# Will this change to a Trainium2 kernel pass its check?

The kernel runs 3 model parts in a row (loftr, citri, dsdec) on the 8 cores of one Trainium2 chip. It is written with Tile and Bass and kept as a source tree under src/, which a build step joins into one file. The check builds it, runs it in the instruction-level simulator with the race detector on, and compares the outputs with a reference. The source before the change passes.

## The change

~~~diff
--- a/src/dsdec/query.py
+++ b/src/dsdec/query.py
@@ -4,7 +4,7 @@
 from src.common.gemm import product
 def project(k, n):
     nc, a = k.nc, k.a
-    q, r, kv = a.f32(1)[:, 0:96], a.f32(2)[0:64, 0:96], a.f32(3)[0:48, 0:72]
+    q, r = a.f32(1)[:, 0:96], a.f32(2)[0:64, 0:96]
     nc.scalar.wait_ge(k.dve, n.dve)
     nc.scalar.activation(out=a.x3q[:], in_=a.x3[:], func=AF.Square).then_inc(k.act, 1)
     stream.wait(nc.tensor, k, WQ)
@@ -19,8 +19,6 @@
     product(k, a.f32(5)[:, 0:48], ((a.ones10[:], a.x3q[:, b, :]) for b in range(8))).then_inc(k.pe, 1)
     product(k, a.f32(0)[0:48, 0:1], ((a.x3q[:, b, :], a.ones10[:, 0:1]) for b in range(8))).then_inc(k.pe, 1)
     heads(r, 128, 64)
-    nc.tensor.wait_ge(k.small.latent, 16)
-    product(k, kv, ((a.x3[:, i % 8, :], a.wkv[:, i, :]) for i in range(16))).then_inc(k.pe, 1)
     for i, (out, src, m) in enumerate(((a.r3[:], a.f32(5)[:, 0:48], 128), (a.r3c[:], a.f32(0)[0:48, 0:1], 48))):
         nc.scalar.wait_ge(k.pe, n.pe + i + 2)
         nc.scalar.activation(out=out, in_=src, func=AF.Ln, bias=a.eps[:m, 1:2]).then_inc(k.act, 1)
@@ -30,12 +28,8 @@
     for pe, (out, src, m) in ((1, (a.qn, q, 128)), (4, (a.qr, r, 64))):
         nc.vector.wait_ge(k.pe, n.pe + pe)
         nc.vector.tensor_tensor(out[:], src.rearrange("p (h t) -> p h t", h=2), spread(a.r3[0:m, :], 1, 2), OP.mult).then_inc(k.dve, 1)
-    return n._replace(pe=n.pe + 5, act=n.act + 5, dve=n.dve + 2)
-def latents(k, n, pe, act, mark):
-    k.nc.scalar.wait_ge(k.act, act)
-    k.nc.scalar.wait_ge(k.pe, pe)
-    k.nc.scalar.activation(out=k.a.kvs[:], in_=k.a.f32(3)[0:48, 0:72], func=AF.Copy, scale=k.a.r3c[:, 0:1]).then_inc(mark, 1)
-def absorb(k, n, q, mark):
+    return n._replace(pe=n.pe + 4, act=n.act + 5, dve=n.dve + 2)
+def absorb(k, n, q, mark, kvs):
     nc, a = k.nc, k.a
     nc.tensor.wait_ge(k.act, q.act)
     nc.tensor.wait_ge(k.dve, q.dve - 1)
@@ -44,14 +38,20 @@
             at = (2 * c + h) * 48
             ins = nc.tensor.matmul(a.f32(5)[:, at:at + 48], a.wukT[:, h, c * 128:c * 128 + 128], a.qn[:, h, :], start=True, stop=True)
     ins.then_inc(k.pe, 1)
+    nc.tensor.wait_ge(k.small.latent, 16)
+    kv = a.f32(3)[0:48, 0:72]
+    product(k, kv, ((a.x3[:, i % 8, :], a.wkv[:, i, :]) for i in range(16))).then_inc(k.pe, 1)
     nc.tensor.wait_ge(k.dve, q.dve)
     nc.tensor.matmul(a.f32(0)[0:64, 0:96], a.turn[:], a.qr[:].rearrange("p h t -> p (h t)"), start=True, stop=True).then_inc(k.pe, 1)
     nc.scalar.wait_ge(k.pe, n.pe + 1)
     qs = a.qs[:].rearrange("p s i b -> p i s b")
     nc.scalar.copy(qs[:, 0:8], a.f32(5)[:, 0:384].rearrange("p (i s b) -> p i s b", i=8, s=8)).then_inc(mark, 1)
-    nc.vector.wait_ge(k.pe, n.pe + 2)
+    nc.scalar.wait_ge(k.act, q.act)
+    nc.scalar.wait_ge(k.pe, n.pe + 2)
+    nc.scalar.activation(out=a.kvs[:], in_=kv, func=AF.Copy, scale=a.r3c[:, 0:1]).then_inc(kvs, 1)
+    nc.vector.wait_ge(k.pe, n.pe + 3)
     nc.vector.tensor_copy(qs[0:64, 8:10], a.f32(0)[0:64, 0:96].rearrange("p (i s b) -> p i s b", i=2, s=8)).then_inc(mark, 1)
-    return n._replace(pe=n.pe + 2)
+    return n._replace(pe=n.pe + 3)
 def scatter(k):
     exchange.broadcast(k.tc, (k.a.kvall[:], k.a.kvs[:], dict(rearrange="R (S b) c -> S b R c")),
                        (k.a.qall[:].rearrange("p r i b -> p r (i b)"), k.a.qs[:].rearrange("p s i b -> p (s i b)"), dict(rearrange="R p (S f) -> S p R f")))
--- a/src/schedule.py
+++ b/src/schedule.py
@@ -122,14 +122,14 @@
         n = w = down.own(k, n, range(5, 8))
         n = gate.forward(k, n)
         n = q = query3.project(k, n)
+        n = query3.absorb(k, n, q, k.mark.qs, k.mark.kvs)
+        k.nc.tensor.wait_ge(k.mark.qs, 2)
+        k.nc.tensor.wait_ge(k.mark.kvs, 1)
         n = h = down.scaled(k, n, w.pe)
-        query3.latents(k, n, q.pe, q.act, k.mark.kvs)
         n = down.received(k, n)
-        n = query3.absorb(k, n, q, k.mark.qs)
-        k.nc.tensor.wait_ge(k.mark.qs, 2)
         n = cache.rotary(k, n, (1, 2, 3))
         n = g = down.gated(k, n, h.act)
-        consts.warm(k, 6, 10)
+        consts.warm(k, 4, 10)
         n = cache.latents(k, n, 3, ((4, 0, 0), (5, 7, 0), (4, 0, 1)))
         n = out2.turn(k, n, g.dve, k.mark.y1r)
         consts.warm(k, 1, 14)
~~~

## Review

The diff moves the latent product and the kvs activation into absorb, and moves absorb and its waits before down.scaled in src/schedule.py. This look reads the schedule around that hunk: what stands before and after the moved calls, and which counts do down.scaled, down.received and down.gated receive?

~~~text
$ cat -n src/schedule.py | sed -n '85,160p'
85	        n = norm2.run(k, n, c, fill)
86	        k.nc.vector.wait_ge(k.dve, n.dve)
87	        k.nc.vector.nop().then_inc(k.mark.h3, 1)
88	        k.nc.scalar.wait_ge(k.act, n.act)
89	        k.nc.scalar.nop().then_inc(k.mark.y0r, 1)
90	        close(k, n, "dense")
91	    k.tc.no_sync_barrier()
92	    return n, pe[3], two
93	def half(k, n, pe, two):
94	    with section(k, "pair", "01237", plan2.PAIR, ("gate", 3, "e2s psend", "45")):
95	        n = vectors.pad(k, n, k.a.wgate)
96	        dve = n.dve
97	        n = cache.copied(k, n, 2, two, pe)
98	        n = up.run(k, n, True, dve)
99	        n = vectors.gains(k, n, k.a.wq3, 0, 384, stream.landed(k, plan3.WQ))
100	        before = n.act
101	        stream.behind(k, 2)
102	        stream.run(k, plan3.LAT[3], [load3.cache(k, 3), load3.cache(k, 4), load3.rotary(k), load2.excite(k)])
103	        load3.latent(k)
104	        n = up.run(k, n, False, free=[before - 3 + b for b in range(4)], between=down.rows(k, n, before))
105	        n = n._replace(pe=n.pe + 1)
106	        n = gate.sums(k, n, k.mark.gate)
107	        m, act = n, n.act
108	        n = down.partial(k, n, range(1), act)
109	        n = gate.squeeze(k, n, k.mark.gate)
110	        n = vectors.gains(k, n, k.a.wkv, 0, 72, (k.small.latent, 16))
111	        n = down.partial(k, n, range(1, 8), act)
112	        close(k, n, "pair")
113	    return n
114	def third(k, n):
115	    a = k.a
116	    with section(k, "gate", "01234567", plan3.GATE, ("kvs", 1, "kvs"), ("qs", 2, "qs y1r")):
117	        stream.behind(k, 3)
118	        stream.run(k, plan3.LAT[5], load3.third(k))
119	        n = down.own(k, n, range(5))
120	        t = cache.turn_keys(k, n, 5)
121	        n = gate.excite(k, t, lambda n: cache.copy_keys(k, n, 5, t.pe))
122	        n = w = down.own(k, n, range(5, 8))
123	        n = gate.forward(k, n)
124	        n = q = query3.project(k, n)
125	        n = h = down.scaled(k, n, w.pe)
126	        query3.latents(k, n, q.pe, q.act, k.mark.kvs)
127	        n = down.received(k, n)
128	        n = query3.absorb(k, n, q, k.mark.qs)
129	        k.nc.tensor.wait_ge(k.mark.qs, 2)
130	        n = cache.rotary(k, n, (1, 2, 3))
131	        n = g = down.gated(k, n, h.act)
132	        consts.warm(k, 6, 10)
133	        n = cache.latents(k, n, 3, ((4, 0, 0), (5, 7, 0), (4, 0, 1)))
134	        n = out2.turn(k, n, g.dve, k.mark.y1r)
135	        consts.warm(k, 1, 14)
136	        close(k, n, "gate")
137	    return n
138	def fourth(k, n):
139	    with section(k, "attend", "01234567", plan3.ATTEND, ("mixs", 1, "mixs")):
140	        stream.behind(k, 4)
141	        stream.run(k, plan3.WUV + 3, load3.fourth(k))
142	        t = latent.turn(k, n)
143	        n = p = scores.pack(k, t)
144	        n = final.blank(k, n)
145	        n = vectors.pad(k, n, k.a.wupg)
146	        n = g = latent.gains(k, n, t.pe)
147	        k.nc.tensor.wait_ge(k.act, p.act)
148	        k.nc.tensor.wait_ge(k.dve, p.dve)
149	        n = scores.past(k, n, 0, range(2))
150	        n = key = latent.sums(k, n)
151	        n = u = scores.past(k, n, 0, range(2, 5))
152	        n = weights.maximum(k, n, 0, u.pe)
153	        n = scores.new(k, n, key.dve)
154	        n = b = weights.bias(k, n, 0)
155	        n = e = weights.powers(k, n, 0, b.dve)
156	        n = v = scores.past(k, n, 1, range(5))
157	        consts.warm(k, 7, 16)
158	        n = f = weights.factors(k, n, 0, e.act)
159	        n = c = weights.turn(k, n, 0, f.dve)
160	        n = weights.maximum(k, n, 1, v.pe)
~~~

Lines 124 to 131 show down.scaled given w.pe, down.received given n, and down.gated given h.act. This look, from those names, opens src/citri/down.py: which banks do these calls use, and on which counts do they wait?

~~~text
$ cat -n src/citri/down.py | sed -n '1,80p'
1	from src.citri.config import NEXT, SUM, VEC
2	from src.citri.pair import HALF
3	from src.citri.plan import WDOWN
4	from src.common import stream
5	from src.common.gemm import block, product
6	from src.common.ops import AF, OP
7	W, BANK = 14, 5
8	def begin(k, n):
9	    a = k.a
10	    k.nc.gpsimd.memset(a.pat[:, 0:6], 1.0).then_inc(k.pool, 1)
11	    k.nc.gpsimd.memset(a.pat[:, 6:7], 128.0).then_inc(k.pool, 1)
12	    k.nc.gpsimd.memset(a.pat[:, 7:14], 0.0).then_inc(k.pool, 1)
13	    return n._replace(pool=n.pool + 3)
14	def bias(k):
15	    k.nc.sync.dma_start(out=k.a.brow[0:1, 0:2, :].rearrange("o i c -> o (i c)"), in_=k.ins["citri_b_down0"].rearrange("(o c) -> o c", o=1)).then_inc(k.small.bdown, 16)
16	def rows(k, n, act):
17	    nc, a = k.nc, k.a
18	    out = [a.f32(BANK)[:, o * W:o * W + W] for o in range(8)]
19	    def piece(i):
20	        nc.tensor.wait_ge(k.act, act + i + 1)
21	        for o in range(8):
22	            ins = nc.tensor.matmul(out[o], block(a.wdown, i, o), a.hid2[:, i, :, NEXT.start:SUM + 1:2], start=False, stop=i == 7, skip_group_check=True)
23	        return ins
24	    def between(o):
25	        if o == 0:
26	            stream.wait(nc.tensor, k, WDOWN)
27	            nc.tensor.wait_ge(k.small.bdown, 16)
28	            nc.tensor.wait_ge(k.act, act)
29	            for i in range(8):
30	                nc.tensor.matmul(out[i], a.brow[:, i // 4, i % 4 * 128:i % 4 * 128 + 128], a.pat[:], start=i == 0, stop=False, skip_group_check=True)
31	        elif o > 1:
32	            piece(o - 2)
33	        if o == 7:
34	            piece(6)
35	            piece(7).then_inc(k.pe, 1)
36	    return between
37	def partial(k, n, blocks, act):
38	    nc, a = k.nc, k.a
39	    for i, o in enumerate(blocks):
40	        out = a.f32(o % 4)[:, 0:128]
41	        if o >= 4:
42	            nc.tensor.wait_ge(k.act, act + o - 3)
43	        product(k, out, ((block(a.wdown, i, o), a.hid2[:, i, 1, 0:128]) for i in range(8))).then_inc(k.pe, 1)
44	        at = VEC["b_down"] + o
45	        nc.scalar.wait_ge(k.pe, n.pe + i + 1)
46	        nc.scalar.activation(out=a.psend[:, o, :], in_=out, func=AF.Identity, bias=a.vc2[:, at:at + 1]).then_inc(k.act, 1)
47	    return n._replace(pe=n.pe + len(blocks), act=n.act + len(blocks))
48	def own(k, n, blocks):
49	    for o in blocks:
50	        ins = product(k, k.a.f32(6 + o // 4)[:, o % 4 * 128:o % 4 * 128 + 128], ((block(k.a.wdown, i, o), k.a.hid2[:, i, 0, 0:128]) for i in range(8)))
51	        if o % 4 == 3:
52	            ins.then_inc(k.pe, 1)
53	            n = n._replace(pe=n.pe + 1)
54	    return n
55	def scaled(k, n, pe):
56	    for o in range(8):
57	        k.nc.scalar.wait_ge(k.pe, pe - 1 + o // 4)
58	        k.nc.scalar.mul(k.a.yT[:, o, :], k.a.f32(6 + o // 4)[:, o % 4 * 128:o % 4 * 128 + 128], k.a.gl[:, 2, o:o + 1]).then_inc(k.act, 1)
59	    return n._replace(act=n.act + 8)
60	def received(k, n):
61	    a = k.a
62	    k.nc.vector.wait_ge(k.pair.parts, HALF)
63	    for o in range(8):
64	        k.nc.vector.scalar_tensor_tensor(a.y1T[:, o, :], a.precv[:, o, :], a.gl[:, 2, o:o + 1], a.y0o[:, o % 4, :], OP.mult, OP.add).then_inc(k.dve, 1)
65	    return n._replace(dve=n.dve + 8)
66	def gated(k, n, act):
67	    nc, a = k.nc, k.a
68	    nc.vector.wait_ge(k.act, act)
69	    nc.vector.wait_ge(k.dve, n.dve)
70	    for h in range(2):
71	        s = slice(4 * h, 4 * h + 4)
72	        nc.vector.tensor_tensor(a.y1T[:, s, :], a.y1T[:, s, :], a.yT[:, s, :], OP.add).then_inc(k.dve, 1)
73	    return n._replace(dve=n.dve + 2)
~~~

Lines 55 to 58 show down.scaled has the ScalarE read banks 6 and 7 (f32(6 + o // 4)); the absorb that stood after it now stands before. The diff changes warm from 6 to 4. This look reads src/common/consts.py: what does the second argument of warm name, and does warm wait for anything?

~~~text
$ cat -n src/common/consts.py | sed -n '1,50p'
1	import math
2	import concourse.bass as bass
3	import numpy as np
4	from src.common import transposes
5	from src.common.ops import AF, OP
6	from src.loftr.config import EPS, EPS_MIX, ROWS, SMALL
7	def fixed(k, n):
8	    nc, a = k.nc, k.a
9	    for t, v in ((a.ones5[:], 1 / 512), (a.brow[:], 0.0), (a.e0[:], 0.0)):
10	        nc.vector.memset(t, v).then_inc(k.dve, 1)
11	    nc.vector.wait_ge(k.dve, n.dve + 3)
12	    for t, v in ((a.e0[0:1, :], 1.0), *((a.eps[:, i:i + 1], v) for i, v in enumerate((EPS, EPS_MIX, EPS_MIX * SMALL, math.log(SMALL))))):
13	        nc.vector.memset(t, v).then_inc(k.dve, 1)
14	    nc.gpsimd.memset(a.ident[:], 0.0).then_inc(k.pool, 1)
15	    nc.gpsimd.wait_ge(k.pool, n.pool + 1)
16	    nc.gpsimd.affine_select(out=a.ident[:], in_=a.ident[:], compare_op=OP.not_equal, fill=1.0, base=0, pattern=[[-1, 128]], channel_multiplier=1).then_inc(k.pool, 1)
17	    return n._replace(dve=n.dve + 8, pool=n.pool + 2)
18	def means(k, n):
19	    for t, v in ((k.a.ones10[:], 1 / 1024), (k.a.ones11[:], 1 / 2048)):
20	        k.nc.vector.memset(t, v).then_inc(k.dve, 1)
21	    return n._replace(dve=n.dve + 2)
22	def warm(k, bank, count):
23	    for i in range(count):
24	        k.nc.tensor.matmul(k.a.f32(bank)[:, 0:128], k.a.ones5[:], k.a.ones5[:], start=True, stop=True)
25	def edges(k, engine, pid):
26	    table = np.ones((8, 128, 4), np.float32)
27	    own = np.zeros(256, np.float32)
28	    for first, count, before, after in ROWS:
29	        own[first + before:first + count - after] = 1
30	    table[:, :, 0], table[:, :, 1] = own[:128], own[128:]
31	    table[0, :, 2] = 0
32	    table[7, :, 3] = 0
33	    masks = k.nc.inline_tensor(table, name="masks")
34	    engine.dma_start(out=k.a.edge[:], in_=masks[bass.ds(pid, 1), :, :].rearrange("o p f -> (o p) f")).then_inc(k.small.edge, 16)
35	def rows(engine, sem, tile, vectors):
36	    at = 0
37	    for v in vectors:
38	        flat = v.rearrange("(r c) -> r c", c=128) if len(v.shape) == 1 else v.rearrange("j (b c) -> (j b) c", c=128)
39	        engine.dma_start(out=tile[at:at + flat.shape[0], :], in_=flat).then_inc(sem, 16)
40	        at += flat.shape[0]
41	def turn(k, n, rows, count, bank, out):
42	    nc, a = k.nc, k.a
43	    transposes.turn(k, bank, ((rows[0:count, :], 0),)).then_inc(k.pe, 1)
44	    nc.scalar.wait_ge(k.pe, n.pe + 1)
45	    nc.scalar.activation(out=out, in_=a.bf(bank)[:, 0:count], func=AF.Copy).then_inc(k.act, 1)
46	    return n._replace(pe=n.pe + 1, act=n.act + 1)
~~~

The lines of src/citri/down.py place the reads of down.scaled in banks 6 and 7, and lines 130 to 134 of src/schedule.py run cache.rotary and cache.latents with (5, 7, 0) after it. This look, from those calls, asks where these functions and out2.turn are defined and imported.

~~~text
$ grep -rnE 'def (rotary|latents|turn|turn_keys|copy_keys|forward|excite|close|section|product|warm|broadcast|scatter)\(|^(from|import) .*(cache|out2|query3|gate)\b|mark\.(kvs|qs)|"kvs"|f32\(4\)' src
src/citri/gate.py:22:    out = a.f32(4)[:, 0:1]
src/citri/gate.py:29:def excite(k, n, more):
src/citri/gate.py:42:        ins = nc.tensor.matmul(a.f32(4)[:, o:o + 1], a.wex[:, o * 128:o * 128 + 128], a.sqb[:], start=True, stop=True)
src/citri/gate.py:45:    nc.vector.tensor_tensor(a.gl[:, 1, :], a.f32(4)[:, 0:8], a.vc2[:, VEC["b_ex"]:VEC["b_ex"] + 8], OP.add).then_inc(k.dve, 1)
src/citri/gate.py:52:def forward(k, n):
src/citri/load.py:7:def excite(k):
src/citri/out.py:1:def turn(k, n, dve, mark):
src/schedule.py:1:from src.citri import conv, down, gate, pair, up
src/schedule.py:4:from src.citri import out as out2
src/schedule.py:9:from src.dsdec import cache, context, final, latent, scores, vectors, weights
src/schedule.py:15:from src.dsdec import query as query3
src/schedule.py:116:    with section(k, "gate", "01234567", plan3.GATE, ("kvs", 1, "kvs"), ("qs", 2, "qs y1r")):
src/schedule.py:126:        query3.latents(k, n, q.pe, q.act, k.mark.kvs)
src/schedule.py:128:        n = query3.absorb(k, n, q, k.mark.qs)
src/schedule.py:129:        k.nc.tensor.wait_ge(k.mark.qs, 2)
src/common/arena.py:38:    ("kvs", [48, 72], BF), ("kvall", [6, 8, 72], BF), ("latn", [6, 512], BF), ("lsq", [128, 24], BF), ("newg", [128, 4, 6], F32), ("lrs", [128, 6], F32), ("krt", [64, 6], BF),
src/common/sections.py:2:def section(k, name, banks, names, *ready):
src/common/sections.py:7:def close(k, n, name):
src/common/gemm.py:1:def product(k, out, pieces, start=True, stop=True, shared=False):
src/common/consts.py:22:def warm(k, bank, count):
src/common/consts.py:41:def turn(k, n, rows, count, bank, out):
src/common/transposes.py:1:def turn(k, bank, pieces):
src/common/exchange.py:3:def broadcast(tc, *moves):
src/loftr/out.py:5:def turn(k, n):
src/dsdec/latent.py:5:def turn(k, n):
src/dsdec/down.py:10:        ins = product(k, a.f32(4)[:, i * 48:i * 48 + 48], ((block(a.wdown3, 3 * r + o, i)[0:p], a.hidall[0:p, r, o * 48:o * 48 + 48]) for r, o, p in rows))
src/dsdec/down.py:13:    nc.vector.tensor_copy(a.fs[:], a.f32(4)[:, 0:96]).then_inc(k.dve, 1)
src/dsdec/query.py:34:def latents(k, n, pe, act, mark):
src/dsdec/query.py:55:def scatter(k):
src/dsdec/vectors.py:12:def turn(k, n):
src/dsdec/weights.py:13:def turn(k, n, t, dve):
src/dsdec/cache.py:4:def turn_keys(k, n, bank):
src/dsdec/cache.py:8:def copy_keys(k, n, bank, pe):
src/dsdec/cache.py:30:def latents(k, n, first, banks):
src/dsdec/cache.py:33:def rotary(k, n, banks):
src/dsdec/load.py:9:def rotary(k):
src/dsdec/oproj.py:10:        ins = product(k, a.f32(4)[:, i * 48:i * 48 + 48], ((block(a.wo3, h, i), a.mixall[:, :, h * 6:h * 6 + 6]) for h in range(16)))
src/dsdec/oproj.py:13:    nc.vector.tensor_copy(a.os[:].rearrange("p i t -> p (i t)"), a.f32(4)[:, 0:96]).then_inc(mark, 1)
~~~

Lines 22 to 24 show that warm writes columns 0 to 127 of f32(bank) on the TensorE without a wait, and the grep puts gate.excite in bank 4 and cache.rotary and cache.latents in src/dsdec/cache.py. This look asks which banks those write after the moved reads, and behind which waits.

~~~text
$ cat -n src/dsdec/cache.py | sed -n '1,60p'
1	from src.common import stream
2	from src.dsdec.plan import LAT, ROT, WUK
3	from src.common import transposes
4	def turn_keys(k, n, bank):
5	    stream.wait(k.nc.tensor, k, WUK)
6	    transposes.turn(k, bank, ((k.a.wuk[:, c, h, :], h * 512 + c * 128) for h in range(2) for c in range(4))).then_inc(k.pe, 1)
7	    return n._replace(pe=n.pe + 1)
8	def copy_keys(k, n, bank, pe):
9	    k.nc.vector.wait_ge(k.pe, pe)
10	    k.nc.vector.tensor_copy(k.a.wukT[:].rearrange("p h c -> p (h c)"), k.a.bf(bank)).then_inc(k.dve, 1)
11	    return n._replace(dve=n.dve + 1)
12	def turned(k, n, first, banks):
13	    for i, (*pair, act, dve) in enumerate(banks):
14	        for h in range(2):
15	            k.nc.tensor.wait_ge(*((k.dve, dve) if h else (k.act, act)))
16	            if h == 0:
17	                stream.wait(k.nc.tensor, k, LAT[first + i])
18	            cols = [slice(128 * (2 * h + c), 128 * (2 * h + c) + 128) for c in range(2)]
19	            transposes.turn(k, pair[h], ((k.a.lat[first + i][:, j, cols[c]], c * 512 + j * 128) for c in range(2) for j in range(4))).then_inc(k.pe, 1)
20	    return n._replace(pe=n.pe + 2 * len(banks))
21	def copied(k, n, first, banks, pe, alone=False):
22	    nc = k.nc
23	    act, dve = (nc.scalar, nc.scalar.copy, k.act), (nc.vector, nc.vector.tensor_copy, k.dve)
24	    for i, (*pair, _, _) in enumerate(banks):
25	        for h, (engine, copy, sem) in enumerate((dve if alone else act, dve)):
26	            engine.wait_ge(k.pe, pe + 2 * i + h + 1)
27	            copy(k.a.latT[first + i][:, 2 * h:2 * h + 2, :].rearrange("p c s -> p (c s)"), k.a.bf(pair[h])).then_inc(sem, 1)
28	    m = len(banks)
29	    return n._replace(act=n.act + (0 if alone else m), dve=n.dve + (2 * m if alone else m))
30	def latents(k, n, first, banks):
31	    banks = [(x, y, n.act + left, n.dve + left) for x, y, left in banks]
32	    return copied(k, turned(k, n, first, banks), first, banks, n.pe)
33	def rotary(k, n, banks):
34	    nc, a = k.nc, k.a
35	    stream.wait(nc.tensor, k, ROT)
36	    for i in range(3):
37	        bank = a.bf(banks[i])
38	        transposes.turn(k, banks[i], ((a.rot[:, 2 * i + b, j, :], b * 512 + j * 128) for b in range(2) for j in range(4))).then_inc(k.pe, 1)
39	        engine, copy, sem = ((nc.scalar, nc.scalar.copy, k.act) if i == 1 else (nc.vector, nc.vector.tensor_copy, k.dve))
40	        engine.wait_ge(k.pe, n.pe + i + 1)
41	        copy(a.rotT[:, 2 * i:2 * i + 2, :].rearrange("p b s -> p (b s)"), bank[0:64, :]).then_inc(sem, 1)
42	    return n._replace(pe=n.pe + 3, act=n.act + 1, dve=n.dve + 2)
~~~

Line 15 shows the TensorE waits on k.act n.act before the first write of bank 4 by cache.latents, which comes before bank 7, and line 131 of the schedule passes gated's counts. New waits on mark.kvs need their owner: this look reads src/common/sections.py, from section and close. What does a ready triple do, and are marks cleared there?

~~~text
$ cat -n src/common/sections.py | sed -n '1,40p'
1	CLOSERS = 4
2	def section(k, name, banks, names, *ready):
3	    done = {(getattr(k.fin, name), CLOSERS): k.a.pick(names, banks)} | {(getattr(k.mark, m), value): k.a.pick(*what) for m, value, *what in ready}
4	    return k.tc.tile_critical(name=name, done=done)
5	def solo(k, mark, *tensors):
6	    return k.tc.tile_critical(name=mark, done={(getattr(k.mark, mark), 1): list(tensors)})
7	def close(k, n, name):
8	    for engine, sem, count in ((k.nc.tensor, k.pe, n.pe), (k.nc.scalar, k.act, n.act), (k.nc.vector, k.dve, n.dve), (k.nc.gpsimd, k.pool, n.pool)):
9	        engine.wait_ge(sem, count)
10	        engine.nop().then_inc(getattr(k.fin, name), 1)
~~~

The memory side is open: the latent product now reads x3 and wkv while the ScalarE may write qs. From those tile names in the diff, this look asks where x3, wkv, qs, qn, qr, r3c and kvs are placed, listed in sections and used.

~~~text
$ grep -rnE '"qs"|"x3"|"wkv"|"kvs"|\b(x3|wkv|kvs|qs|r3c|qn|qr)\b' src
src/citri/gate.py:56:    out = a.x3[:].rearrange("p b (r c) -> p b r c", r=8)
src/citri/plan.py:3:    "ones10 vc2 diag wdown wsq vr3 vc3 csb cs turn ub mu2 c2 c2q rs3 pat qs qpad whose "
src/citri/plan.py:6:    "brow pat y0o gb2 h3 h3p hid2 vc2 wup wdown wsq ysb wgate latT2 vc3 wq3 lat3 lat4 rot wkv wex "
src/schedule.py:110:        n = vectors.gains(k, n, k.a.wkv, 0, 72, (k.small.latent, 16))
src/schedule.py:116:    with section(k, "gate", "01234567", plan3.GATE, ("kvs", 1, "kvs"), ("qs", 2, "qs y1r")):
src/schedule.py:126:        query3.latents(k, n, q.pe, q.act, k.mark.kvs)
src/schedule.py:128:        n = query3.absorb(k, n, q, k.mark.qs)
src/schedule.py:129:        k.nc.tensor.wait_ge(k.mark.qs, 2)
src/common/arena.py:36:    ("x3f", [128, 8, 48], F32), ("x3", [128, 8, 48], BF), ("x3q", [128, 8, 48], BF), ("r3", [128, 48], F32), ("r3c", [48, 1], F32),
src/common/arena.py:37:    ("qn", [128, 2, 48], BF), ("qr", [64, 2, 48], BF), ("qs", [128, 8, 10, 6], BF), ("qall", [128, 8, 10, 6], BF), ("qpad", [128, 5, 6, 32], BF),
src/common/arena.py:38:    ("kvs", [48, 72], BF), ("kvall", [6, 8, 72], BF), ("latn", [6, 512], BF), ("lsq", [128, 24], BF), ("newg", [128, 4, 6], F32), ("lrs", [128, 6], F32), ("krt", [64, 6], BF),
src/common/arena.py:61:       ("wkv", [128, 16, 72], BF), ("wuk", [128, 4, 2, 128], BF), ("wukT", [128, 2, 512], BF)]
src/common/kernel.py:10:MARKS = "begun keep0 keep1 norm3 state gate kvs qs mixs os hid3 pair y0 y0r y1r h3 parts rows1 y1 out0 out1 out2 out3"
src/dsdec/query.py:9:    nc.scalar.activation(out=a.x3q[:], in_=a.x3[:], func=AF.Square).then_inc(k.act, 1)
src/dsdec/query.py:15:            ins = product(k, out[:, h * 48:h * 48 + 48], ((a.wq3[:, i, c], a.x3[:, i % 8, :], *ready[i]) for i in range(16)))
src/dsdec/query.py:23:    product(k, kv, ((a.x3[:, i % 8, :], a.wkv[:, i, :]) for i in range(16))).then_inc(k.pe, 1)
src/dsdec/query.py:24:    for i, (out, src, m) in enumerate(((a.r3[:], a.f32(5)[:, 0:48], 128), (a.r3c[:], a.f32(0)[0:48, 0:1], 48))):
src/dsdec/query.py:30:    for pe, (out, src, m) in ((1, (a.qn, q, 128)), (4, (a.qr, r, 64))):
src/dsdec/query.py:37:    k.nc.scalar.activation(out=k.a.kvs[:], in_=k.a.f32(3)[0:48, 0:72], func=AF.Copy, scale=k.a.r3c[:, 0:1]).then_inc(mark, 1)
src/dsdec/query.py:45:            ins = nc.tensor.matmul(a.f32(5)[:, at:at + 48], a.wukT[:, h, c * 128:c * 128 + 128], a.qn[:, h, :], start=True, stop=True)
src/dsdec/query.py:48:    nc.tensor.matmul(a.f32(0)[0:64, 0:96], a.turn[:], a.qr[:].rearrange("p h t -> p (h t)"), start=True, stop=True).then_inc(k.pe, 1)
src/dsdec/query.py:50:    qs = a.qs[:].rearrange("p s i b -> p i s b")
src/dsdec/query.py:51:    nc.scalar.copy(qs[:, 0:8], a.f32(5)[:, 0:384].rearrange("p (i s b) -> p i s b", i=8, s=8)).then_inc(mark, 1)
src/dsdec/query.py:53:    nc.vector.tensor_copy(qs[0:64, 8:10], a.f32(0)[0:64, 0:96].rearrange("p (i s b) -> p i s b", i=2, s=8)).then_inc(mark, 1)
src/dsdec/query.py:56:    exchange.broadcast(k.tc, (k.a.kvall[:], k.a.kvs[:], dict(rearrange="R (S b) c -> S b R c")),
src/dsdec/query.py:57:                       (k.a.qall[:].rearrange("p r i b -> p r (i b)"), k.a.qs[:].rearrange("p s i b -> p (s i b)"), dict(rearrange="R p (S f) -> S p R f")))
src/dsdec/mlp.py:11:        nc.vector.tensor_tensor(a.xn[:, h, :], a.x3[:], o[:, h, :], OP.add).then_inc(k.dve, 1)
src/dsdec/plan.py:3:    "ident ones5 eps e2r sq sqb vc2 gl wex wuk x3f x3 x3q r3 r3c ones10 wq3 wkv qn qr turn wukT rot rotT lat3 lat4 lat5 latT3 latT4 latT5 wuv0 wuv1 wuv2 wdown hid2 precv yT y0o y1T "
src/dsdec/plan.py:13:    "ones5 oall x3 xn xnq vc3 xg2 ones11 eps r4 wgate wupg wdown3 gt ut tt "
src/dsdec/vectors.py:29:    for t in (a.qs[:], a.qpad[:]):
src/dsdec/load.py:14:    k.nc.sync.dma_start(out=k.a.wkv[:], in_=k.ins["dsdec_w_kv"].rearrange("(b p) c -> p b c", p=128)).then_inc(k.small.latent, 16)
~~~

The sections lines show a ready triple maps a mark value to picked tiles and that no mark is cleared there; the grep puts x3, qs, kvs and wkv in src/common/arena.py lines 36 to 61. This look, from those lines, asks where they lie: may qs or kvs share bytes with x3 or wkv, and what does pick mean?

~~~text
$ cat -n src/common/arena.py | sed -n '26,105p'
26	]
27	KEEP = [("y0c", [128, 4, 182], BF), ("y0o", [128, 4, 128], BF), ("y0r", [128, 2, 512], BF)]
28	ACT2 = [
29	    ("ub", [128, 8, 128], BF), ("c2", [128, 8, 128], BF), ("c2q", [128, 8, 128], BF), ("mu2", [128, 128], F32), ("rs3", [128, 128], F32),
30	    ("h3", [128, 8, 129], BF), ("gb2", [128, 8], F32), ("h3p", [128, 8, 129], BF),
31	    ("hid2", [128, 8, 2, 132], BF), ("pat", [128, 14], BF), ("precv", [128, 8, 128], BF), ("yT", [128, 8, 128], BF), ("ysb", [128, 8], BF),
32	    ("e2s", [128, 121], BF), ("e2r", [128, 8, 121], BF), ("sq", [128, 4], F32), ("sqb", [128, 1], BF), ("gl", [128, 3, 8], F32),
33	    ("y1T", [128, 8, 128], BF), ("y1r", [128, 1024], BF),
34	]
35	ACT3 = [
36	    ("x3f", [128, 8, 48], F32), ("x3", [128, 8, 48], BF), ("x3q", [128, 8, 48], BF), ("r3", [128, 48], F32), ("r3c", [48, 1], F32),
37	    ("qn", [128, 2, 48], BF), ("qr", [64, 2, 48], BF), ("qs", [128, 8, 10, 6], BF), ("qall", [128, 8, 10, 6], BF), ("qpad", [128, 5, 6, 32], BF),
38	    ("kvs", [48, 72], BF), ("kvall", [6, 8, 72], BF), ("latn", [6, 512], BF), ("lsq", [128, 24], BF), ("newg", [128, 4, 6], F32), ("lrs", [128, 6], F32), ("krt", [64, 6], BF),
39	    ("newT", [128, 5, 6], BF), ("P", [96, 2, 512], BF), ("smx", [96, 2, 6], F32), ("sown", [96, 2, 3], F32), ("snew", [96, 2], F32), ("dg", [96, 2, 96], BF), ("PT", [128, 2, 4, 96], BF), ("pn", [96, 2, 6], BF), ("PTn", [6, 2, 96], BF), ("ctxT", [128, 4, 96], BF),
40	    ("y2T", [128, 16, 48], BF), *((f"y2r{q}", [48, 512], BF) for q in range(4)), ("rotT", [64, 6, 512], BF),
41	]
42	PSEND = [("psend", [128, 8, 128], BF)]
43	ACT3B = [
44	    ("mixs", [128, 16, 6], BF), ("mixall", [128, 8, 96], BF), ("os", [128, 2, 48], BF), ("oall", [128, 8, 96], BF),
45	    ("xn", [128, 16, 48], F32), ("xnq", [128, 16, 48], BF), ("xg2", [128, 16, 48], BF), ("r4", [128, 48], F32),
46	    ("gt", [128, 3, 48], F32), ("tt", [128, 3, 48], F32), ("ut", [128, 3, 48], F32), ("hid3", [128, 3, 48], BF), ("fs", [128, 96], BF),
47	]
48	W1 = [("wk", [128, 4, 512], BF), ("wv", [128, 4, 512], BF), ("wq", [128, 4, 512], BF), ("wo", [128, 4, 512], BF)]
49	W1B = [("wdown", [128, 8, 1024], BF)]
50	W1C = [("wupg", [128, 16, 384], BF)]
51	W2 = [("wmup", [128, 4, 1024], BF), ("wmdown", [128, 8, 512], BF)]
52	W2B = [("wgate", [128, 16, 384], BF), ("hidall", [128, 8, 144], BF), ("fall", [128, 8, 96], BF)]
53	W3 = [("wup", [128, 8, 1024], BF)]
54	W3B = [(f"wuv{b}", [128, 2048], BF) for b in range(4)]
55	W4 = [(f"latT{b}", [128, 4, 512], BF) for b in range(3)]
56	DIAG = [("diag", [128, 8, 11, 128], BF)]
57	DIAGB = [*((f"latT{b}", [128, 4, 512], BF) for b in range(3, 6)), ("wo3", [128, 16, 256], BF)]
58	LATE = [("wdown3", [128, 24, 256], BF)]
59	OWN = [("wq3", [128, 16, 384], BF), ("wsq", [128, 8, 128], BF), ("wex", [128, 1024], BF), *((f"lat{b}", [128, 4, 512], BF) for b in range(6)),
60	       ("rot", [128, 6, 4, 64], BF),
61	       ("wkv", [128, 16, 72], BF), ("wuk", [128, 4, 2, 128], BF), ("wukT", [128, 2, 512], BF)]
62	def plan():
63	    spots, marks = {}, {}
64	    def put(mark, base, items, room=None):
65	        got, end = lay(base, *items)
66	        assert room is None or end <= base + room, (mark, end - base, room)
67	        spots.update(got)
68	        marks[mark] = end
69	        return end
70	    a = put("const", BASE, CONST)
71	    b = max(put("act1", a, ACT1), put("act3", a, ACT3))
72	    c = put("keep", b, KEEP)
73	    d = put("act2", c, ACT2)
74	    put("psend", spots["c2"][0], PSEND, 2048)
75	    put("act3b", c, ACT3B, 12832)
76	    e = put("w1", d, W1)
77	    put("w1b", d, W1B, e - d)
78	    put("w1c", d, W1C, e - d)
79	    f = put("w2", e, W2)
80	    put("w2b", e, W2B, f - e)
81	    h = put("w3", f, W3)
82	    put("w3b", f, W3B, h - f)
83	    f = put("w4", h, W4)
84	    g = put("diag", f, DIAG)
85	    put("diagb", f, DIAGB, g - f)
86	    put("own", g, OWN)
87	    put("late", g, LATE, 12288)
88	    return spots, marks
89	class Arena:
90	    def __init__(self, nc):
91	        spots, marks = plan()
92	        0 and print({k: v - BASE for k, v in marks.items()}, "room", END - BASE)
93	        self.slab = nc.alloc_sbuf_tensor("slab", [128, (END - BASE) // 2 - 64], BF)
94	        for name, (offset, shape, dtype) in spots.items():
95	            setattr(self, name, nc.alloc_sbuf_tensor_at(name, shape, dtype, offset=offset))
96	        self.lat, self.latT, self.wuv = ([getattr(self, f"{name}{b}") for b in range(count)] for name, count in (("lat", 6), ("latT", 6), ("wuv", 4)))
97	        self.y2r = [getattr(self, f"y2r{q}") for q in range(4)]
98	        self.bank = [nc.alloc_psum_tensor(f"bank{i}", [128, 512], F32) for i in range(BANKS)]
99	    def pick(self, names, banks=""):
100	        return [getattr(self, n)[:] for n in names.split()] + [self.bank[int(b)][:] for b in banks]
101	    def f32(self, i):
102	        return self.bank[i][:]
103	    def bf(self, i):
104	        return self.bank[i][:].bitcast(BF)
~~~

The waits in the changed functions are open. This look opens src/dsdec/query.py before the change, named in the diff: which banks, waits and counts do project and absorb use, and does anything read bank 4 there?

~~~text
$ cat -n src/dsdec/query.py | sed -n '1,58p'
1	from src.common import exchange, stream
2	from src.common.ops import AF, OP, spread
3	from src.dsdec.plan import WQ
4	from src.common.gemm import product
5	def project(k, n):
6	    nc, a = k.nc, k.a
7	    q, r, kv = a.f32(1)[:, 0:96], a.f32(2)[0:64, 0:96], a.f32(3)[0:48, 0:72]
8	    nc.scalar.wait_ge(k.dve, n.dve)
9	    nc.scalar.activation(out=a.x3q[:], in_=a.x3[:], func=AF.Square).then_inc(k.act, 1)
10	    stream.wait(nc.tensor, k, WQ)
11	    def heads(out, at, m):
12	        for h in range(2):
13	            c = slice(h * 192 + at, h * 192 + at + m)
14	            ready = [[(k.dve, n.dve - 1 + i // 4)] if i in (0, 4) else [] for i in range(16)]
15	            ins = product(k, out[:, h * 48:h * 48 + 48], ((a.wq3[:, i, c], a.x3[:, i % 8, :], *ready[i]) for i in range(16)))
16	        ins.then_inc(k.pe, 1)
17	    heads(q, 0, 128)
18	    nc.tensor.wait_ge(k.act, n.act + 1)
19	    product(k, a.f32(5)[:, 0:48], ((a.ones10[:], a.x3q[:, b, :]) for b in range(8))).then_inc(k.pe, 1)
20	    product(k, a.f32(0)[0:48, 0:1], ((a.x3q[:, b, :], a.ones10[:, 0:1]) for b in range(8))).then_inc(k.pe, 1)
21	    heads(r, 128, 64)
22	    nc.tensor.wait_ge(k.small.latent, 16)
23	    product(k, kv, ((a.x3[:, i % 8, :], a.wkv[:, i, :]) for i in range(16))).then_inc(k.pe, 1)
24	    for i, (out, src, m) in enumerate(((a.r3[:], a.f32(5)[:, 0:48], 128), (a.r3c[:], a.f32(0)[0:48, 0:1], 48))):
25	        nc.scalar.wait_ge(k.pe, n.pe + i + 2)
26	        nc.scalar.activation(out=out, in_=src, func=AF.Ln, bias=a.eps[:m, 1:2]).then_inc(k.act, 1)
27	        nc.scalar.wait_ge(k.act, n.act + 2 * i + 2)
28	        nc.scalar.activation(out=out, in_=out, func=AF.Exp, scale=-0.5).then_inc(k.act, 1)
29	    nc.vector.wait_ge(k.act, n.act + 3)
30	    for pe, (out, src, m) in ((1, (a.qn, q, 128)), (4, (a.qr, r, 64))):
31	        nc.vector.wait_ge(k.pe, n.pe + pe)
32	        nc.vector.tensor_tensor(out[:], src.rearrange("p (h t) -> p h t", h=2), spread(a.r3[0:m, :], 1, 2), OP.mult).then_inc(k.dve, 1)
33	    return n._replace(pe=n.pe + 5, act=n.act + 5, dve=n.dve + 2)
34	def latents(k, n, pe, act, mark):
35	    k.nc.scalar.wait_ge(k.act, act)
36	    k.nc.scalar.wait_ge(k.pe, pe)
37	    k.nc.scalar.activation(out=k.a.kvs[:], in_=k.a.f32(3)[0:48, 0:72], func=AF.Copy, scale=k.a.r3c[:, 0:1]).then_inc(mark, 1)
38	def absorb(k, n, q, mark):
39	    nc, a = k.nc, k.a
40	    nc.tensor.wait_ge(k.act, q.act)
41	    nc.tensor.wait_ge(k.dve, q.dve - 1)
42	    for c in range(4):
43	        for h in range(2):
44	            at = (2 * c + h) * 48
45	            ins = nc.tensor.matmul(a.f32(5)[:, at:at + 48], a.wukT[:, h, c * 128:c * 128 + 128], a.qn[:, h, :], start=True, stop=True)
46	    ins.then_inc(k.pe, 1)
47	    nc.tensor.wait_ge(k.dve, q.dve)
48	    nc.tensor.matmul(a.f32(0)[0:64, 0:96], a.turn[:], a.qr[:].rearrange("p h t -> p (h t)"), start=True, stop=True).then_inc(k.pe, 1)
49	    nc.scalar.wait_ge(k.pe, n.pe + 1)
50	    qs = a.qs[:].rearrange("p s i b -> p i s b")
51	    nc.scalar.copy(qs[:, 0:8], a.f32(5)[:, 0:384].rearrange("p (i s b) -> p i s b", i=8, s=8)).then_inc(mark, 1)
52	    nc.vector.wait_ge(k.pe, n.pe + 2)
53	    nc.vector.tensor_copy(qs[0:64, 8:10], a.f32(0)[0:64, 0:96].rearrange("p (i s b) -> p i s b", i=2, s=8)).then_inc(mark, 1)
54	    return n._replace(pe=n.pe + 2)
55	def scatter(k):
56	    exchange.broadcast(k.tc, (k.a.kvall[:], k.a.kvs[:], dict(rearrange="R (S b) c -> S b R c")),
57	                       (k.a.qall[:].rearrange("p r i b -> p r (i b)"), k.a.qs[:].rearrange("p s i b -> p (s i b)"), dict(rearrange="R p (S f) -> S p R f")))
~~~

src/common/arena.py lines 35 to 41 and 61 place qs and kvs in ACT3 beside x3 in one laid list and wkv in OWN; lines 99 to 100 show pick returns tiles and banks; query.py lines 5 to 57 mention no bank 4. Bank 4 before warm stays open: who reads it, and on which count, in src/citri/gate.py?

~~~text
$ cat -n src/citri/gate.py | sed -n '8,70p'
8	def sums(k, n, mark):
9	    nc, a = k.nc, k.a
10	    y = a.f32(BANK)[:, 0:8 * W].rearrange("p (b j c) -> p b j c", b=8, j=2)
11	    nc.gpsimd.wait_ge(k.pool, n.pool)
12	    nc.gpsimd.tensor_copy(a.e2s[:, X].rearrange("p (b c) -> p b c", b=4), a.y0o[:, :, NEXT]).then_inc(mark, 1)
13	    nc.vector.wait_ge(k.pe, n.pe)
14	    with nc.allow_low_precision(reason="sums of all positions as operands of PE"):
15	        nc.vector.tensor_reduce(a.ysb[:], y[:, :, :, 6], AX.X, OP.add).then_inc(k.dve, 1)
16	    nc.vector.tensor_copy(a.e2s[:, ROWS].rearrange("p (b j c) -> p b j c", b=8, j=2), y[:, :, :, 0:6]).then_inc(mark, 1)
17	    return n._replace(dve=n.dve + 1)
18	def squeeze(k, n, mark):
19	    nc, a = k.nc, k.a
20	    stream.wait(nc.tensor, k, WSQ)
21	    nc.tensor.wait_ge(k.dve, n.dve)
22	    out = a.f32(4)[:, 0:1]
23	    product(k, out, ((a.wsq[:, i, :], a.ysb[:, i:i + 1]) for i in range(8))).then_inc(k.pe, 1)
24	    nc.vector.wait_ge(k.pe, n.pe + 1)
25	    nc.vector.tensor_copy(a.e2s[:, SQ:SQ + 1], out).then_inc(mark, 1)
26	    return n._replace(pe=n.pe + 1)
27	def gather(k):
28	    exchange.broadcast(k.tc, (k.a.e2r[:], k.a.e2s[:], exchange.GATHER))
29	def excite(k, n, more):
30	    nc, a = k.nc, k.a
31	    nc.vector.tensor_reduce(a.sq[:, 0:1], a.e2r[:, :, SQ], AX.X, OP.add).then_inc(k.dve, 1)
32	    nc.scalar.wait_ge(k.dve, n.dve + 1)
33	    nc.scalar.activation(out=a.sqb[:], in_=a.sq[:, 0:1], func=AF.Relu, scale=1 / 1024, bias=a.vc2[:, VEC["b_sq"]:VEC["b_sq"] + 1]).then_inc(k.act, 1)
34	    parts = a.e2r[:, :, ROWS].rearrange("p (q h) (b j c) -> p h j b q c", h=2, b=8, j=2)
35	    for h in range(2):
36	        out = a.x3f[:].rearrange("p b (q h c) -> p h b q c", q=4, h=2)[:, h]
37	        nc.vector.tensor_tensor(out, parts[:, h, 0], parts[:, 1 - h, 1], OP.add).then_inc(k.dve, 1)
38	    n, act = more(n._replace(act=n.act + 1, dve=n.dve + 3)), n.act + 1
39	    stream.wait(nc.tensor, k, WEX)
40	    nc.tensor.wait_ge(k.act, act)
41	    for o in range(8):
42	        ins = nc.tensor.matmul(a.f32(4)[:, o:o + 1], a.wex[:, o * 128:o * 128 + 128], a.sqb[:], start=True, stop=True)
43	    ins.then_inc(k.pe, 1)
44	    nc.vector.wait_ge(k.pe, n.pe + 1)
45	    nc.vector.tensor_tensor(a.gl[:, 1, :], a.f32(4)[:, 0:8], a.vc2[:, VEC["b_ex"]:VEC["b_ex"] + 8], OP.add).then_inc(k.dve, 1)
46	    nc.scalar.wait_ge(k.dve, n.dve + 1)
47	    nc.scalar.activation(out=a.gl[:, 1, :], in_=a.gl[:, 1, :], func=AF.Tanh, scale=0.5).then_inc(k.act, 1)
48	    nc.scalar.preload_act_table_set("natural_log_exp_and_others")
49	    nc.vector.wait_ge(k.act, n.act + 1)
50	    nc.vector.scalar_tensor_tensor(a.gl[:, 2, :], a.gl[:, 1, :], 1.0, a.gl[:, 0, :], OP.add, OP.mult).then_inc(k.dve, 1)
51	    return n._replace(pe=n.pe + 1, act=n.act + 1, dve=n.dve + 2)
52	def forward(k, n):
53	    nc, a = k.nc, k.a
54	    x = a.e2r[:, :, X].rearrange("p r (b c) -> p b r c", b=4)
55	    t = a.x3f[:].rearrange("p b (r c) -> p b r c", r=8)
56	    out = a.x3[:].rearrange("p b (r c) -> p b r c", r=8)
57	    nc.vector.wait_ge(k.dve, n.dve)
58	    nc.vector.tensor_tensor(a.x3f[:], a.x3f[:], spread(a.gl[:, 2, :], 2, 48), OP.mult).then_inc(k.dve, 1)
59	    nc.vector.wait_ge(k.dve, n.dve + 1)
60	    for h in range(2):
61	        nc.vector.tensor_tensor(out[:, 4 * h:4 * h + 4], t[:, 4 * h:4 * h + 4], x, OP.add).then_inc(k.dve, 1)
62	    return n._replace(dve=n.dve + 3)
~~~

Bank 4 is read by the VectorE at gate.py line 45, counted in dve, then forward adds 3; query.py lines 14 and 15 put the TensorE behind n.dve, before warm. Still open from schedule line 134: which banks does out2.turn write after the moved calls, and which tile does it write in relation to mark.y1r?

~~~text
$ cat -n src/citri/out.py | sed -n '1,30p'
1	def turn(k, n, dve, mark):
2	    nc, a = k.nc, k.a
3	    for b in range(8):
4	        nc.tensor.wait_ge(k.dve, dve - 1 + b // 4)
5	        ins = nc.tensor.transpose(a.bf(6)[:, b * 128:b * 128 + 128], a.y1T[:, b, :], a.ident[:])
6	    ins.then_inc(k.pe, 1)
7	    nc.scalar.wait_ge(k.pe, n.pe + 1)
8	    nc.scalar.copy(a.y1r[:], a.bf(6)).then_inc(mark, 1)
9	    return n._replace(pe=n.pe + 1)
10	def places(k, every):
11	    return [[(every[96 + 116 * r:212 + 116 * r, :], k.a.y1r[0:116, :]), (every[12 * r:12 * r + 12, :], k.a.y1r[116:128, :])] for r in range(8)]
~~~

out.py lines 4 and 5 write bank 6 behind dve - 1, so behind gated and its wait on h.act. It copies to y1r at mark.y1r. Still open from sections.py lines 3 and 5: does anything clear mark.kvs, mark.qs, or small.latent, and who uses y1r afterwards?

~~~text
$ grep -rnE 'y1r|getattr\(|solo\(|small\.latent|scatter\(|clear|absorb\(|query3\.|MARKS|, ones5|ones5\[|parts, ?|pair\.parts' src
src/citri/down.py:62:    k.nc.vector.wait_ge(k.pair.parts, HALF)
src/citri/out.py:8:    nc.scalar.copy(a.y1r[:], a.bf(6)).then_inc(mark, 1)
src/citri/out.py:11:    return [[(every[96 + 116 * r:212 + 116 * r, :], k.a.y1r[0:116, :]), (every[12 * r:12 * r + 12, :], k.a.y1r[116:128, :])] for r in range(8)]
src/citri/pair.py:5:    with solo(k, "pair", k.a.h3[:], k.a.h3p[:], *tensors):
src/citri/pair.py:10:    with solo(k, "parts", k.a.psend[:], k.a.precv[:]):
src/citri/pair.py:11:        exchange.to_partner(k, ((k.pair.credit, HALF), (k.act, n.act)), k.a.precv[:], k.a.psend[:], k.pair.parts)
src/citri/pair.py:12:        k.nc.gpsimd.nop().then_inc(k.mark.parts, 1)
src/schedule.py:110:        n = vectors.gains(k, n, k.a.wkv, 0, 72, (k.small.latent, 16))
src/schedule.py:116:    with section(k, "gate", "01234567", plan3.GATE, ("kvs", 1, "kvs"), ("qs", 2, "qs y1r")):
src/schedule.py:124:        n = q = query3.project(k, n)
src/schedule.py:126:        query3.latents(k, n, q.pe, q.act, k.mark.kvs)
src/schedule.py:128:        n = query3.absorb(k, n, q, k.mark.qs)
src/schedule.py:134:        n = out2.turn(k, n, g.dve, k.mark.y1r)
src/schedule.py:184:    with solo(k, "keep0", k.y0[:, :], a.y0r[:]):
src/schedule.py:191:    pair.parts(k, n)
src/schedule.py:193:    with solo(k, "y0", k.y0[:, :]):
src/schedule.py:196:    query3.scatter(k)
src/schedule.py:198:    with solo(k, "rows1", k.y1[:, :], a.y1r[:]):
src/schedule.py:199:        rows.send(k, (out2.places(k, k.y1), k.far.y1, k.sent.y1, ((k.mark.y1r, 1),)))
src/schedule.py:203:    with solo(k, "keep1", k.y1[:, :], a.y1r[:]):
src/schedule.py:204:        rows.keep(k, out2.places(k, k.y1), k.own.y1, (k.mark.y1r, 1))
src/schedule.py:221:    with solo(k, "y1", k.y1[:, :]):
src/common/arena.py:33:    ("y1T", [128, 8, 128], BF), ("y1r", [128, 1024], BF),
src/common/arena.py:96:        self.lat, self.latT, self.wuv = ([getattr(self, f"{name}{b}") for b in range(count)] for name, count in (("lat", 6), ("latT", 6), ("wuv", 4)))
src/common/arena.py:97:        self.y2r = [getattr(self, f"y2r{q}") for q in range(4)]
src/common/arena.py:100:        return [getattr(self, n)[:] for n in names.split()] + [self.bank[int(b)][:] for b in banks]
src/common/sections.py:3:    done = {(getattr(k.fin, name), CLOSERS): k.a.pick(names, banks)} | {(getattr(k.mark, m), value): k.a.pick(*what) for m, value, *what in ready}
src/common/sections.py:5:def solo(k, mark, *tensors):
src/common/sections.py:6:    return k.tc.tile_critical(name=mark, done={(getattr(k.mark, mark), 1): list(tensors)})
src/common/sections.py:10:        engine.nop().then_inc(getattr(k.fin, name), 1)
src/common/consts.py:9:    for t, v in ((a.ones5[:], 1 / 512), (a.brow[:], 0.0), (a.e0[:], 0.0)):
src/common/consts.py:24:        k.nc.tensor.matmul(k.a.f32(bank)[:, 0:128], k.a.ones5[:], k.a.ones5[:], start=True, stop=True)
src/common/norms.py:10:def center(k, n, parts, squares):
src/common/kernel.py:10:MARKS = "begun keep0 keep1 norm3 state gate kvs qs mixs os hid3 pair y0 y0r y1r h3 parts rows1 y1 out0 out1 out2 out3"
src/common/kernel.py:21:        self.small, self.fin, self.mark = sems("small", SMALL), sems("fin", SECTIONS), sems("mark", MARKS)
src/loftr/mlp.py:17:    n = norms.mean(k, n, a.ones5[:], 7, NP, [a.x1b[:, b, :] for b in range(4)], a.mu1[:])
src/loftr/mlp.py:22:    n = norms.deviation(k, n, a.ones5[:], 0, NP, [(a.c1q[:, b, :], n.act - 1 + b // 2) for b in range(4)], a.eps[:, 0:1], a.rs2[:])
src/build.py:52:            if ours and (n not in self.tree.body or getattr(n, "level", 0)):
src/build.py:85:        at = f"{path_of(self.name)}:{getattr(n, 'lineno', 0)}"
src/build.py:116:            outer = [*a.defaults, *filter(None, a.kw_defaults), *getattr(n, "decorator_list", ())]
(47 lines in all)
~~~

The grep shows mark.kvs and mark.qs named in src/schedule.py lines 116 to 128 and small.latent handed to vectors.gains at line 110, with y1r sent at line 199 and kept at line 204, both given mark.y1r; its list was cut at 40 of 47 lines, so clears are not fully excluded.

## Verdict

1. The change puts the latent product and the kvs activation into absorb, runs absorb before down.scaled, and warms bank 4 instead of 6.
2. Counts: project adds 4 to pe, absorb adds 3, formerly 5 and 2. Inside absorb the increments come in the order bank 5, kv, bank 0, and the waits n.pe+1, +2, +3 match. r3c is waited for with q.act.
3. Banks 6 and 7: the qs mark formerly followed down.scaled on the ScalarE; now it does not. out.py line 5 writes bank 6 behind the line 4 waits on gated's counts, and gated waits for h.act (down.py line 68). cache.py line 15 waits for an n.act that includes the eight scaled reads before bank 7.
4. Bank 4: gate.py line 45 reads it; query.py line 15 puts the TensorE behind the dve count after it, so warm is ordered.
5. Bank 3: rotary writes it; the new wait on mark.kvs orders that after the kvs read. Banks 1 and 2 are covered by q.dve, banks 0 and 5 by mark.qs 2.
6. SBUF: qs, kvs and x3 lie side by side in ACT3, wkv in OWN (arena.py lines 35 to 61), so the qs write beside the kv product shares no bytes.
7. Blocking: absorb waits on project's counts and small.latent, none on scaled or received, so no cycle appears.
8. Weighed most: bank 6, closed by step 3. Open: a clear of marks in the unprinted grep lines, unlikely.

Forecast: passes.

## The check

~~~text
tile_stack_loftr_citri_dsdec.py: 49 modules, 1683 lines
Relative error of output 0 in the simulator: 2.717e-03
Relative error of output 1 in the simulator: 4.004e-03
Relative error of output 2 in the simulator: 4.572e-03
1 passed
~~~

## What the pass rests on

The run passed, and bank 6 is the weightiest point: down.scaled now follows the TensorE waits on mark.qs and mark.kvs. This look asks whether the line consts.warm(k, 4, 10) occurs once in src/schedule.py, and which other warm lines and waits of the TensorE stand there.

~~~text
$ grep -rnE 'consts\.warm|tensor\.wait_ge|down\.(scaled|gated)|query3\.' src/schedule.py
22:        k.nc.tensor.wait_ge(k.dve, 1)
23:        consts.warm(k, 3, 60)
26:        consts.warm(k, 5, 12)
54:        consts.warm(k, 5, 38)
124:        n = q = query3.project(k, n)
125:        n = query3.absorb(k, n, q, k.mark.qs, k.mark.kvs)
126:        k.nc.tensor.wait_ge(k.mark.qs, 2)
127:        k.nc.tensor.wait_ge(k.mark.kvs, 1)
128:        n = h = down.scaled(k, n, w.pe)
131:        n = g = down.gated(k, n, h.act)
132:        consts.warm(k, 4, 10)
135:        consts.warm(k, 1, 14)
147:        k.nc.tensor.wait_ge(k.act, p.act)
148:        k.nc.tensor.wait_ge(k.dve, p.dve)
157:        consts.warm(k, 7, 16)
163:        consts.warm(k, 7, 8)
170:        consts.warm(k, 7, 6)
173:        consts.warm(k, 3, 24)
196:    query3.scatter(k)
210:        consts.warm(k, 3, 32)
219:        consts.warm(k, 6, 24)
230:        consts.warm(k, 1, 30)
~~~

This look asks where docs describe how the race detector orders a PSUM write against an earlier read of another engine.

~~~text
$ grep -rnE '[Rr]ace ?([Cc]ondition|detector)|SemaphoreRace|happens.before' docs
(library or docs, not printed)
~~~

Line 132 of src/schedule.py is the one line that warms bank 4 with count 10. The page docs/trainium-docs/memories/02-psum.md, line 206, says that the simulator reports unordered accesses of two engines to one bank and quadrant. This run asks whether warming bank 6 there, with the new order kept, fails.

The move from bank 6 to bank 4 for the warm matmuls guards the ScalarE reads of down.scaled, which take bank 6 for blocks 0 to 3. Before the change, mark.qs was met after those reads, so the TensorE was behind them. Now the ScalarE raises mark.kvs and its part of mark.qs before them, and cache.rotary adds no TensorE wait on k.act; the wait on act comes in cache.latents, after the warm. With bank 6 the matmuls may overwrite a bank that is still being read, and the kernel should fail as a data race in PSUM.

~~~diff
--- a/src/schedule.py
+++ b/src/schedule.py
@@ -129,7 +129,7 @@
         n = down.received(k, n)
         n = cache.rotary(k, n, (1, 2, 3))
         n = g = down.gated(k, n, h.act)
-        consts.warm(k, 4, 10)
+        consts.warm(k, 6, 10)
         n = cache.latents(k, n, 3, ((4, 0, 0), (5, 7, 0), (4, 0, 1)))
         n = out2.turn(k, n, g.dve, k.mark.y1r)
         consts.warm(k, 1, 14)
~~~

The check should fail with a data race: the race detector should name a TensorE matmul from src/common/consts.py line 24 and a ScalarE read from src/citri/down.py line 58 on bank 6, as RaceCondition or PsumBankConflict.

~~~text
tile_stack_loftr_citri_dsdec.py: 49 modules, 1683 lines
E   concourse.bass_interp.WorkerRaceCondition: Worker process crashed during simulation: 1 (exit code 1), 2 (exit code 1), 3 (exit code 1), 4 (exit code 1), 5 (exit code 1), 6 (exit code 1), 7 (exit code 1), 8 (exit code 1)
E   Worker 1 raised bass_rust.PsumBankConflict: PSUM bank conflict (core 0): PE WRITE(bank6) and the earlier Activation READ(bank6) both use PSUM bank 6, partitions 0-31, and nothing orders them: the earlier instruction is Activation instruction #103 and engine PE is only synchronized with Activation instructions through #99. Two engines may not access one 2048-byte PSUM bank within the same 32-partition quadrant at the same time, reads included and whether or not their bytes overlap (here partitions 0-127 on Activation and 0-127 on PE): the bank is one single-ported RAM per partition and the hardware does not arbitrate. On trn2 the NEFF runs to completion and NRT reports TRAINIUM_NC_ERROR_TYPE_PSUM_COLLISION (NRT_EXEC_COMPLETED_WITH_ERR, code 1004), a colliding read can return corrupted data and a colliding Activation or DVE write is mostly dropped; measured for every pairing of a PE write, an Activation read or write and a DVE read or write in one block, clean across quadrants and across banks. Order the two with a semaphore wait, or put them on different banks. (neuron-cc's schedu
E   Prior Instruction I-3563 : ACT Activation wait:S[at_pe]>=76 out=[dt.bfloat16@timed_kernel/yT_185_set+384:[[1024, 128], [1, 128]]] in=[dt.float32@bank6_set+384:[[512, 128], [1, 128]], 0, dt.float32@timed_kernel/gl_191_set+19:[[24, 128], [1, 1]], 0] func=ActivationFunctionType.Identity  update:S[at_act]++1 layer=timed_kernel
E   Current Instruction I-3616 :  PE Matmult out=[dt.float32@bank6_set:[[512, 128], [1, 128]]] in=[dt.bfloat16@timed_kernel/ones5_95_set:[[128, 128], [1, 128]], dt.bfloat16@timed_kernel/ones5_95_set:[[128, 128], [1, 128]]] start_tensor_calc=True stop_tensor_calc=True tile_size=(128, 128) tile_position=(0, 0)  layer=timed_kernel
E   Prior READ AP: PhysicalAccessPattern(ap=[[512, 128], [1, 128]], offset=384, dtype=dt.float32, dynamic_ap_info=None, memref='bank6', memsetref='bank6_set', shape_register=None, bass_ap=None)
E   Current WRITE AP: PhysicalAccessPattern(ap=[[512, 128], [1, 128]], offset=0, dtype=dt.float32, dynamic_ap_info=None, memref='bank6', memsetref='bank6_set', shape_register=None, bass_ap=None)
E   Prior Instruction Traceback:
E     File "test_sim_stack_loftr_citri_dsdec.py", line 1161, in test_tile_stack_loftr_citri_dsdec
E       _rtest()
E     File "test_sim_stack_loftr_citri_dsdec.py", line 867, in test_tile_stack_loftr_citri_dsdec
E       _ret = tile_stack_loftr_citri_dsdec_kernel(tc, ins, outs)
E     File "src/main.py:9, in tile_stack_loftr_citri_dsdec_kernel
E       schedule__run(common_kernel__Kernel(tc, ins, outs))
E     File "src/schedule.py:192, in schedule__run
E       n = schedule__third(k, n)
E     File "src/schedule.py:128, in schedule__third
E       n = h = citri_down__scaled(k, n, w.pe)
E     File "src/citri/down.py:58, in citri_down__scaled
E       k.nc.scalar.mul(k.a.yT[:, o, :], k.a.f32(6 + o // 4)[:, o % 4 * 128:o % 4 * 128 + 128], k.a.gl[:, 2, o:o + 1]).then_inc(k.act, 1)
E   Current Instruction Traceback:
E     File "test_sim_stack_loftr_citri_dsdec.py", line 1161, in test_tile_stack_loftr_citri_dsdec
E       _rtest()
E     File "test_sim_stack_loftr_citri_dsdec.py", line 867, in test_tile_stack_loftr_citri_dsdec
E       _ret = tile_stack_loftr_citri_dsdec_kernel(tc, ins, outs)
E     File "src/main.py:9, in tile_stack_loftr_citri_dsdec_kernel
E       schedule__run(common_kernel__Kernel(tc, ins, outs))
E     File "src/schedule.py:192, in schedule__run
E       n = schedule__third(k, n)
E     File "src/schedule.py:132, in schedule__third
E       common_consts__warm(k, 6, 10)
E     File "src/common/consts.py:24, in common_consts__warm
E       k.nc.tensor.matmul(k.a.f32(bank)[:, 0:128], k.a.ones5[:], k.a.ones5[:], start=True, stop=True)
E   (The other workers' errors are in this exception's `raised`, and on stderr.)
1 failed
~~~

## Why

In src/schedule.py the ScalarE formerly raised its part of mark.qs after down.scaled's reads of bank 6 (src/citri/down.py line 58). Now it raises that part and mark.kvs before them, so the TensorE waits on these marks do not cover the reads. The change warms bank 4 instead, whose VectorE read at src/citri/gate.py line 45 is covered by the TensorE waits on k.dve in src/dsdec/query.py lines 14 and 15. With line 132 alone set back to bank 6, the run raised PsumBankConflict: the TensorE was synchronized through Activation instruction #99, the read was #103. The mark.kvs wait and the new pe counts were not tested alone. In these versions the ten warm matmuls held where TensorE waits covered the earlier reads of their bank, and failed where the waits stopped short of down.scaled's reads.

Read before the verdict: src/schedule.py:85-160, src/citri/down.py:1-80, src/common/consts.py:1-50, src/dsdec/cache.py:1-60, src/common/sections.py:1-40, src/common/arena.py:26-105, src/dsdec/query.py:1-58, src/citri/gate.py:8-70, src/citri/out.py:1-30.
